# Will this change to a Trainium2 kernel pass its check?

The kernel runs 3 model parts in a row (gemma1b, dsv2, olmo1) on the 8 cores of one Trainium2 chip. It is written with Tile and Bass and kept as a source tree under src/, which a build step joins into one file. The check builds it, runs it in the instruction-level simulator with the race detector on, and compares the outputs with a reference. The source before the change passes.

## The change

~~~diff
--- a/src/common/stream.py
+++ b/src/common/stream.py
@@ -5,13 +5,19 @@
     def __init__(self, k, depth=16):
         self.k, self.depth, self.count = k, depth, 0
         self.ring = [k.tc.alloc_semaphore(f"stream{i}") for i in range(depth)]
-    def load(self, out, in_, after=(), run=None):
+        self.issued = []
+    def load(self, out, in_, after=(), run=None, ahead=None):
         sp = self.k.sp
         sp.wait(after)
         turn, slot = divmod(self.count, self.depth)
         self.count += 1
         if turn:
             sp.wait(Mark(self.ring[slot], 16 * turn))
+        if ahead:
+            sp.wait(self.issued[-ahead])
         sp.eng.dma_start(out=out, in_=in_, **({"max_dma_last_dim": run} if run else {})).then_inc(self.ring[slot], 16)
-        return Mark(self.ring[slot], 16 * (turn + 1))
+        self.issued.append(Mark(self.ring[slot], 16 * (turn + 1)))
+        return self.issued[-1]
+    def pieces(self, pairs, after=(), run=None, ahead=None):
+        return [self.load(out, in_, after, run, ahead) for out, in_ in pairs]
 
--- a/src/dsv2/inputs.py
+++ b/src/dsv2/inputs.py
@@ -12,13 +12,15 @@
     kv, raw = tiles(k.ins["dsv2_w_kv"], 0, 16), k.sb["d_wkv_raw"]
     k.m["d_wkv_raw"] = [k.stream.load(raw[:, :, 0:128], kv[:, :, bass.ds((k.sp_pid // 2) * 128, 128)], after),
                         k.stream.load(raw[:, :, 128:192], kv[:, :, 512:576])]
-def load_tiles(k, name, k0, k1, after=()):
+def load_tiles(k, name, k0, k1, after=(), ahead=None):
     out = {"w_q": "d_wq_raw", "w_lift": "d_lift", "w_o": "d_wo"}[name]
-    k.m.setdefault(("loaded", out), []).append(k.stream.load(k.sb[out][:, k0:k1, :], tiles(k.ins[f"dsv2_{name}"], k0, k1), after))
-def load_up(k, name, k0, after=()):
-    k1 = k0 + 4
-    out = k.sb[f"d_{name}"][:, FF * k0 : FF * k1].rearrange("p (k c) -> p k c", c=FF)
-    k.m.setdefault(f"d_{name}", []).append(k.stream.load(out, tiles(k.ins[f"dsv2_w_{name}"], k0, k1), after))
+    step = 4 if ahead else k1 - k0
+    pairs = [(k.sb[out][:, i : i + step, :], tiles(k.ins[f"dsv2_{name}"], i, i + step)) for i in range(k0, k1, step)]
+    k.m.setdefault(("loaded", out), []).append(k.stream.pieces(pairs, after, ahead=ahead))
+def load_up(k, name, after=(), ahead=None):
+    out = k.sb[f"d_{name}"][:, 0 : 16 * FF].rearrange("p (k c) -> p k c", c=FF)
+    src = tiles(k.ins[f"dsv2_w_{name}"], 0, 16)
+    k.m[f"d_{name}"] = k.stream.pieces([(out[:, i, :], src[:, i, :]) for i in range(16)], after, ahead=ahead)
 def pad(k, after):
     k.pool.wait(after)
     for name in ("d_gate", "d_up"):
@@ -27,9 +29,11 @@
     for rows in (slice(32, 64), slice(64, 128)):
         k.pool.wait(k.pool.last)
         k.m["d_down zeros"] = k.pool.done(k.nc.gpsimd.memset(k.sb["d_down"][rows, 5, :], 0.0))
-def load_down(k, hidden, after):
-    for j in hidden:
+def load_down(k, after, ahead=None):
+    pairs = []
+    for j in range(6):
         rows = 128 if j < 5 else HIDDEN[5][1]
-        src = k.ins["dsv2_w_down"][128 * j : 128 * j + rows, :]
-        k.m.setdefault("d_down", []).append(k.stream.load(k.sb["d_down"][0:rows, j, :], src, [after, k.m["folded"], k.m["d_down zeros"]], run=1024))
+        for cols in (slice(0, 1024), slice(1024, 2048)):
+            pairs.append((k.sb["d_down"][0:rows, j, cols], k.ins["dsv2_w_down"][128 * j : 128 * j + rows, cols]))
+    k.m["d_down"] = k.stream.pieces(pairs, [after, k.m["folded"], k.m["d_down zeros"]], run=1024, ahead=ahead)
 
--- a/src/phases/dsv2.py
+++ b/src/phases/dsv2.py
@@ -15,18 +15,11 @@
     lift.values(k, g, d)
     lift.scale_keys(k, g, 0, a)
     lift.scale_keys(k, g, 1, b)
-def stream_for_mlp(k, part):
-    if part == 0:
-        inputs.load_up(k, "gate", 0, [k.m["y", 0].ready, k.m["x1", 2], k.m["y_attn", 1]])
-        inputs.load_up(k, "gate", 4, k.m["y", 1].ready)
-        inputs.load_up(k, "gate", 8, k.m["yr", 1].ready)
-    elif part == 1:
-        inputs.load_tiles(k, "w_o", 0, 16, k.m["kvT", 0].ready)
-        for name, k0 in (("gate", 12), ("up", 0), ("up", 4), ("up", 8)):
-            inputs.load_up(k, name, k0)
-        inputs.load_up(k, "up", 12, k.m["d_mix", 0])
-    else:
-        inputs.load_down(k, range(6), k.m["xg", 0])
+def stream_for_mlp(k):
+    inputs.load_up(k, "gate", [k.m["x1", 2], k.m["y_attn", 1]], 3)
+    inputs.load_tiles(k, "w_o", 0, 16, ahead=2)
+    inputs.load_up(k, "up", ahead=3)
+    inputs.load_down(k, (), 2)
 def first_half(k):
     project.latents(k, 0, 4)
     late_end(k)
@@ -53,7 +46,6 @@
     attend.scores(k, 1, 0, 4)
     attend.scores(k, 1, 1, 5)
     out.send(k, 0, 2)
-    stream_for_mlp(k, 2)
     finish.spread_rows(k, 1)
     mlp.zero_rows(k)
     attend.softmax(k, 1, (4, 5))
@@ -66,8 +58,7 @@
     attend.mix(k, 1, 0, 0)
     attend.mix(k, 1, 1, 1)
 def dsv2_attention(k):
-    stream_for_mlp(k, 0)
+    stream_for_mlp(k)
     first_half(k)
-    stream_for_mlp(k, 1)
     second_half(k)
 
--- a/src/phases/mlp.py
+++ b/src/phases/mlp.py
@@ -1,4 +1,5 @@
 from src.common import act_tables
+from src.common.warm import warm
 from src.dsv2 import fold
 from src.dsv2 import inputs as d_inputs
 from src.gemma1b import attend, finish, inputs, mlp, out
@@ -45,10 +46,11 @@
         if n > 2:
             fold.fold_tile(k, "wq", n - 3)
     d_inputs.zero_down(k)
-    late(k, 0)
+    warm(k, 6, 6)
     finish.start(k, 0, 7)
     fold.fold_tile(k, "wq", 3)
     finish.end(k, 0, 4)
+    late(k, 0)
     late(k, 1)
     finish.send(k, 0, 5)
     fold.fold_tile(k, "wq", 4)
~~~

## Review

The diff drops waits on y, yr, kvT, d_mix and xg from the weight loads and puts all of these loads ahead of first_half. In src/phases/dsv2.py, around the hunks, which calls run between the old places of the loads, and what stands before dsv2_attention?

~~~text
$ cat -n src/phases/dsv2.py | sed -n '1,75p'
1	from src.dsv2 import attend, inputs, lift, mlp, out, project
2	from src.gemma1b import finish
3	from src.gemma1b import mlp as g_mlp
4	from src.phases.mlp import gemma1b_down, late_end
5	def queries(k, g, banks):
6	    for part, bank in zip((2, 0, 1), banks):
7	        project.query_tile(k, g, part, bank)
8	    project.rotate_queries(k, g, banks[0])
9	def lift_half(k, g, banks):
10	    a, b, c, d = banks
11	    lift.latent_squares(k, g)
12	    lift.keys(k, g, 0, a)
13	    lift.keys(k, g, 1, b)
14	    lift.latent_scales(k, g, c)
15	    lift.values(k, g, d)
16	    lift.scale_keys(k, g, 0, a)
17	    lift.scale_keys(k, g, 1, b)
18	def stream_for_mlp(k, part):
19	    if part == 0:
20	        inputs.load_up(k, "gate", 0, [k.m["y", 0].ready, k.m["x1", 2], k.m["y_attn", 1]])
21	        inputs.load_up(k, "gate", 4, k.m["y", 1].ready)
22	        inputs.load_up(k, "gate", 8, k.m["yr", 1].ready)
23	    elif part == 1:
24	        inputs.load_tiles(k, "w_o", 0, 16, k.m["kvT", 0].ready)
25	        for name, k0 in (("gate", 12), ("up", 0), ("up", 4), ("up", 8)):
26	            inputs.load_up(k, name, k0)
27	        inputs.load_up(k, "up", 12, k.m["d_mix", 0])
28	    else:
29	        inputs.load_down(k, range(6), k.m["xg", 0])
30	def first_half(k):
31	    project.latents(k, 0, 4)
32	    late_end(k)
33	    project.rotate_keys(k, 0, 5)
34	    queries(k, 0, (5, 6, 7))
35	    g_mlp.late_product(k, 2)
36	    lift_half(k, 0, (4, 5, 2, 3))
37	    project.latents(k, 1, 0)
38	    attend.scores(k, 0, 0, 6)
39	    attend.scores(k, 0, 1, 7)
40	    attend.softmax(k, 0, (6, 7))
41	    project.rotate_keys(k, 1, 1)
42	    queries(k, 1, (5, 0, 1))
43	    attend.turn_probs(k, 0, 0, 2)
44	    attend.turn_probs(k, 0, 1, 3)
45	    attend.mix(k, 0, 0, 6)
46	    attend.mix(k, 0, 1, 7)
47	    finish.spread_rows(k, 0)
48	def second_half(k):
49	    gemma1b_down(k, 2)
50	    lift_half(k, 1, (4, 5, 0, 1))
51	    out.w_o(k, 0, 3)
52	    out.residual(k, 0, 3)
53	    attend.scores(k, 1, 0, 4)
54	    attend.scores(k, 1, 1, 5)
55	    out.send(k, 0, 2)
56	    stream_for_mlp(k, 2)
57	    finish.spread_rows(k, 1)
58	    mlp.zero_rows(k)
59	    attend.softmax(k, 1, (4, 5))
60	    finish.turn_all_rows(k, 0, (0, 1))
61	    finish.start(k, 2, 6)
62	    finish.turn_all_rows(k, 1, (2, 3))
63	    finish.end(k, 2, 7)
64	    attend.turn_probs(k, 1, 0, 2)
65	    attend.turn_probs(k, 1, 1, 3)
66	    attend.mix(k, 1, 0, 0)
67	    attend.mix(k, 1, 1, 1)
68	def dsv2_attention(k):
69	    stream_for_mlp(k, 0)
70	    first_half(k)
71	    stream_for_mlp(k, 1)
72	    second_half(k)
~~~

Lines 31 to 47 stand between the first three gate loads and the w_o load, and lines 49 to 55 before load_down; what precedes dsv2_attention was not shown. The tiles written early are d_gate, d_up, d_wo and d_down, named in the diff. Where is each placed, read and written in src/?

~~~text
$ grep -rnE 'd_gate|d_up|d_wo\b|d_down|"gate"|"up"|k\.m\["y|k\.m\["yr|d_wq_raw|d_lift"' src
src/olmo1/inputs.py:14:def load_wo(k, after):
src/olmo1/project.py:14:    k.m["y1T"] = k.exchange.gather(k.sb["y1T"][:].rearrange("p r m t -> p r (m t)"), k.sb["y1_first"][:].rearrange("p m t -> p (m t)"), "R p f -> S p R f",
src/olmo1/project.py:15:                                     after=[k.m["y1 first"]])
src/olmo1/project.py:18:    mean, t = column_sums(k, bank, [y[:, j, :] for j in range(16)], sb["over2048"][:], [k.m["y1T"], k.m["over2048"]])
src/olmo1/project.py:19:    k.dve.wait(k.m["y1T"], t)
src/olmo1/project.py:46:    dve.wait(k.m["o_qkv"], k.m["o_scale"], k.m["y0 read"])
src/olmo1/out.py:11:    k.m["y2b"] = k.banks.free[bank] = tt(k.dve, y2[:], out, sb["y1b"][:, :, 0:48], ALU.add)
src/olmo1/out.py:14:    k.pe.wait(k.m["y2b"], k.banks.free[bank])
src/gemma1b/inputs.py:38:def load_up(k, name, part, k0, k1, after=()):
src/gemma1b/inputs.py:42:def load_down(k, k0, k1, after=()):
src/gemma1b/mlp.py:50:    k.m["y part", g, c] = e
src/gemma1b/mlp.py:53:        k.m["y", g] = k.exchange.scatter(sb[f"y_dst{g}"][:], src[:], "R (S t) c -> S (R t) c", after=[k.m["y part", g, i] for i in range(3)])
src/gemma1b/mlp.py:56:    k.pe.wait(k.m["y", g], k.m["sum8"], k.banks.free[bank])
src/gemma1b/finish.py:17:    k.m["y0b", g] = tt(k.dve, y, yg, sb["x1"][:, :, own(g)], ALU.add)
src/gemma1b/finish.py:19:        k.m["y0 sq", g] = squares(k, y, k.m["y0b", g], sq)
src/gemma1b/finish.py:23:    ready = [k.m["y0 sq", g], k.m["twos"]]
src/gemma1b/finish.py:26:    k.m["yr", g] = k.exchange.gather(sb[f"yr{g}"].bitcast(I32)[:].rearrange("p r a b -> p r (a b)"), src.bitcast(I32)[:].rearrange("p a b -> p (a b)"),
src/gemma1b/finish.py:27:                                      "R p f -> S p R f", after=[a, k.m["y0b", g]])
src/gemma1b/finish.py:39:    k.pool.wait(k.m["yr", g], k.m["up done", 2], k.pool.last)
src/gemma1b/finish.py:41:    k.m["y0 side", g] = copy(k.pool, out, k.sb[f"yr{g}"][:, :, 0:9, :])
src/gemma1b/finish.py:44:    k.pe.wait(k.m["y0 side", g])
src/gemma1b/finish.py:50:    k.pe.wait(k.m["y0b", g])
src/gemma1b/finish.py:53:    k.m["y0 read"] = k.m["rows", "y0_2"].read
src/gemma1b/out.py:26:    k.m["y_attn", a] = t
src/gemma1b/out.py:48:    sq = [squares(k, y[:, i], k.m["y_attn", a], _natural(sb["nsq"][:, :, cols], count)[:, i]) for i in range(count)]
src/phases/last.py:42:        inputs.load_values(k, part, k.m["y0 read"])
src/phases/last.py:43:    inputs.load_wo(k, k.m["d_mix", 1].read)
src/phases/mlp.py:7:    inputs.load_up(k, "w_up", 1, 0, 9, k.m["hT", 0])
src/phases/mlp.py:10:    inputs.load_down(k, 0, 3)
src/phases/mlp.py:11:    inputs.load_down(k, 3, 7)
src/phases/mlp.py:42:    d_inputs.pad(k, [k.m["x1", 2], k.m["y_attn", 1]])
src/phases/attention.py:26:        inputs.load_up(k, "w_gate", 0, k0, k0 + 3)
src/phases/attention.py:29:        inputs.load_up(k, "w_up", 0, k0, k0 + 3)
src/phases/attention.py:120:    inputs.load_up(k, "w_up", 0, 6, 9, k.m["w parts", 0].ready)
src/phases/attention.py:121:    inputs.load_up(k, "w_gate", 1, 0, 9)
src/phases/dsv2.py:20:        inputs.load_up(k, "gate", 0, [k.m["y", 0].ready, k.m["x1", 2], k.m["y_attn", 1]])
src/phases/dsv2.py:21:        inputs.load_up(k, "gate", 4, k.m["y", 1].ready)
src/phases/dsv2.py:22:        inputs.load_up(k, "gate", 8, k.m["yr", 1].ready)
src/phases/dsv2.py:25:        for name, k0 in (("gate", 12), ("up", 0), ("up", 4), ("up", 8)):
src/phases/dsv2.py:26:            inputs.load_up(k, name, k0)
(74 lines in all)
~~~

The output was cut at 40 of 74 lines and did not show the placement, but printed the pad call at src/phases/mlp.py:42 and the readers of k.m["yr", g] in src/gemma1b/finish.py. Where does src/dsv2 place, read and write d_gate, d_up, d_wo and d_down?

~~~text
$ grep -rnE 'd_gate|d_up|d_wo|d_down|FF\b' src/dsv2
src/dsv2/config.py:1:TOKENS, D, FF = 256, 2048, 684
src/dsv2/config.py:5:HIDDEN = [(128 * j, min(128, FF - 128 * j)) for j in range(6)]
src/dsv2/config.py:6:PAD = 128 * 6 - FF
src/dsv2/inputs.py:5:from src.dsv2.config import FF, HIDDEN, PAD
src/dsv2/inputs.py:16:    out = {"w_q": "d_wq_raw", "w_lift": "d_lift", "w_o": "d_wo"}[name]
src/dsv2/inputs.py:18:def load_up(k, name, k0, after=()):
src/dsv2/inputs.py:20:    out = k.sb[f"d_{name}"][:, FF * k0 : FF * k1].rearrange("p (k c) -> p k c", c=FF)
src/dsv2/inputs.py:24:    for name in ("d_gate", "d_up"):
src/dsv2/inputs.py:25:        k.m["d_pad"] = k.pool.done(k.nc.gpsimd.memset(k.sb[name][:, 16 * FF : 16 * FF + PAD], 0.0))
src/dsv2/inputs.py:29:        k.m["d_down zeros"] = k.pool.done(k.nc.gpsimd.memset(k.sb["d_down"][rows, 5, :], 0.0))
src/dsv2/inputs.py:30:def load_down(k, hidden, after):
src/dsv2/inputs.py:34:        k.m.setdefault("d_down", []).append(k.stream.load(k.sb["d_down"][0:rows, j, :], src, [after, k.m["folded"], k.m["d_down zeros"]], run=1024))
src/dsv2/mlp.py:3:from src.dsv2.config import EACH, FF, GROUPS, HIDDEN
src/dsv2/mlp.py:8:        t = mm(k, k.banks.acc(bank, 128, EACH), k.sb[w][:, FF * kt + h0 : FF * kt + h0 + 128], k.sb[f"xg{g}"][:, kt // 2, 128 * (kt % 2) : 128 * (kt % 2) + 128],
src/dsv2/mlp.py:17:    return [_product(k, g, j, w, bank) for w, bank in zip(("d_gate", "d_up"), banks)]
src/dsv2/mlp.py:40:    k.pe.wait(k.m["d_down"], k.m["d_hid", g], k.banks.free[bank])
src/dsv2/mlp.py:44:            t = mm(k, y[:, s, :], sb["d_down"][:, j, 128 * m : 128 * m + 128], sb[f"d_hid{g}"][:, j, :], j == 0, j == 5, mark=j == 5)
src/dsv2/plan.py:2:from src.dsv2.config import EACH, FF, GROUPS, PAD
src/dsv2/plan.py:5:    row("C", 0, ("d_wq", [128, 9, 384], BF), ("d_wkv", [128, 9, 192], BF), ("d_lift", [128, 4, 512], BF), ("d_wo", [128, 16, 256], BF),
src/dsv2/plan.py:6:        ("d_down", [128, 6, 2048], BF))
src/dsv2/plan.py:8:    assert at <= k.sb.at["d_down"] + 5 * 4096
src/dsv2/plan.py:9:    row("A", 0, ("d_gate", [128, 16 * FF + PAD], BF), ("d_up", [128, 16 * FF + PAD], BF))
src/dsv2/out.py:10:    k.pe.wait(k.m["d_mix", g], k.m["loaded", "d_wo"], k.banks.free[bank])
src/dsv2/out.py:13:            k.m["d_out", g] = mm(k, k.banks.acc(bank, 128, 128, 128 * m), sb["d_wo"][:, j, 128 * m : 128 * m + 128],
~~~

The printed line src/phases/mlp.py:42 calls pad, and the hunk of that file moves late(k, 0). What does src/phases/mlp.py do before dsv2_attention, and which loads are issued there?

~~~text
$ cat -n src/phases/mlp.py | sed -n '1,70p'
1	from src.common import act_tables
2	from src.dsv2 import fold
3	from src.dsv2 import inputs as d_inputs
4	from src.gemma1b import attend, finish, inputs, mlp, out
5	UP = ((0, 2), (1, 3))
6	def stream_for_dsv2(k):
7	    inputs.load_up(k, "w_up", 1, 0, 9, k.m["hT", 0])
8	    d_inputs.load_kv(k)
9	    d_inputs.load_tiles(k, "w_lift", 0, 4)
10	    inputs.load_down(k, 0, 3)
11	    inputs.load_down(k, 3, 7)
12	    d_inputs.load_tiles(k, "w_q", 0, 16, [k.m["head scale", "q", 1], k.m["xo"]])
13	def gemma1b_down(k, g, banks=(0, 1, 2)):
14	    for c in range(3):
15	        mlp.down_part(k, g, c, banks[c], c == 1)
16	def beside_up(k, n):
17	    return {
18	        0: [lambda: attend.turn_probs(k, 1, 4), lambda: attend.mix(k, 1, 5)],
19	        1: [lambda: out.partial(k, 1, (6, 7, 5))],
20	        2: [lambda: fold.turn_tables(k, 4)],
21	        9: [lambda: out.late_residual(k, 0, 4, 5)],
22	        11: [lambda: out.late_residual(k, 1, 4, 5)],
23	        12: [lambda: out.late_residual(k, 2, 4, 5)],
24	        13: [lambda: out.late_residual(k, 3, 4, 5)],
25	    }.get(n, []) + {
26	        7: [lambda: fold.fold_tile(k, "wkv", 0), lambda: fold.fold_tile(k, "wkv", 1)],
27	        8: [lambda: fold.fold_tile(k, "wkv", 2), lambda: fold.fold_tile(k, "wkv", 3)],
28	        9: [lambda: fold.fold_tile(k, "wkv", 4), lambda: fold.fold_lift(k, 0)],
29	        10: [lambda: fold.fold_tile(k, "wkv", 5), lambda: fold.fold_lift(k, 1)],
30	        11: [lambda: fold.fold_tile(k, "wkv", 6), lambda: fold.fold_lift(k, 2)],
31	        12: [lambda: fold.fold_tile(k, "wkv", 7), lambda: fold.fold_lift(k, 3)],
32	        13: [lambda: fold.fold_tile(k, "wkv", 8)],
33	    }.get(n, [])
34	def late(k, j):
35	    mlp.late_tile(k, 2, j, UP[j % 2])
36	def gemma1b_mlp(k):
37	    for n, (g, j) in enumerate([(g, j) for js in (range(4), range(4, 7)) for g in (0, 1) for j in js]):
38	        mlp.up_tile(k, g, j, UP[j % 2])
39	        for step in beside_up(k, n):
40	            step()
41	    act_tables.use(k, "exp")
42	    d_inputs.pad(k, [k.m["x1", 2], k.m["y_attn", 1]])
43	    for n, bank in enumerate((4, 5, 6, 7, 4, 5)):
44	        mlp.down_part(k, n // 3, n % 3, bank, n % 3 == 1)
45	        if n > 2:
46	            fold.fold_tile(k, "wq", n - 3)
47	    d_inputs.zero_down(k)
48	    late(k, 0)
49	    finish.start(k, 0, 7)
50	    fold.fold_tile(k, "wq", 3)
51	    finish.end(k, 0, 4)
52	    late(k, 1)
53	    finish.send(k, 0, 5)
54	    fold.fold_tile(k, "wq", 4)
55	    late(k, 2)
56	    finish.start(k, 1, 6)
57	    fold.fold_tile(k, "wq", 5)
58	    finish.end(k, 1, 7)
59	    fold.fold_tile(k, "wq", 6)
60	    late(k, 3)
61	    finish.send(k, 1, 4)
62	    for j in (7, 8):
63	        fold.fold_tile(k, "wq", j)
64	def late_end(k):
65	    act_tables.use(k, "gelu")
66	    for j in (4, 5, 6):
67	        late(k, j)
68	    mlp.late_gelu(k, 2)
69	    act_tables.use(k, "exp")
~~~

The grep put d_gate and d_up from offset 0 in region A, and d_wo and d_down in region C, at src/dsv2/plan.py:5-9. File src/phases/mlp.py showed late tiles, finish.start, finish.send and wq folds still ahead. Which tiles of the dsv2 layer share these two regions?

~~~text
$ cat -n src/dsv2/plan.py | sed -n '1,40p'
1	from src.common.kit import BF, F32
2	from src.dsv2.config import EACH, FF, GROUPS, PAD
3	def place(k):
4	    row = k.sb.row
5	    row("C", 0, ("d_wq", [128, 9, 384], BF), ("d_wkv", [128, 9, 192], BF), ("d_lift", [128, 4, 512], BF), ("d_wo", [128, 16, 256], BF),
6	        ("d_down", [128, 6, 2048], BF))
7	    at = row("C", 24704, ("d_wq_raw", [128, 16, 384], BF), ("d_wkv_raw", [128, 16, 192], BF))
8	    assert at <= k.sb.at["d_down"] + 5 * 4096
9	    row("A", 0, ("d_gate", [128, 16 * FF + PAD], BF), ("d_up", [128, 16 * FF + PAD], BF))
10	    at = row("D", 43712, *((f"yr{h}", [128, 8, 11, 16], BF) for h in (0, 1)),
11	             *((f"kvT{h}", [128, 512], BF) for h in (0, 1)), *((f"kv_src{h}", [128, 64], BF) for h in (0, 1)),
12	             *((f"k_raw{h}", [128, 128], BF) for h in (0, 1)))
13	    at = row("D", at, ("qn", [128, 2, 256], BF), ("q_raw", [128, 256], BF), ("q_rot", [128, 256], BF), ("d_t1", [128, 128], F32),
14	        ("d_t2", [128, 128], F32), ("d_cosT", [128, 256], BF), ("d_sinT", [128, 256], BF), ("d_mix_src", [128, 2, 128], BF),
15	        ("k_rot", [128, 256], BF), ("kn", [128, 2, 256], BF), ("fold", [128, 384], F32))
16	    assert k.sb.at["fold"] == 58304 and at <= 60096
17	    row("D", 56768, ("fold2", [128, 384], F32))
18	    row("D", 60096, ("x2", [128, 2, 256], F32))
19	    row("D", 0, ("lat_sq0", [128, 4, 128], BF), ("lat_r0", [128, 128], F32), ("d_prob0", [128, 2, 128], F32), ("d_probn0", [128, 2, 128], BF),
20	        ("d_probT0", [128, 2, 128], BF), ("d_v", [128, 2, 256], BF), ("d_mix0", [128, 8, 2, 128], BF))
21	    row("D", 8704, ("lat_sq1", [128, 4, 128], BF), ("lat_r1", [128, 128], F32), ("d_probn1", [128, 2, 256], BF), ("d_probT1", [128, 2, 256], BF))
22	    row("D", 13312, ("d_mix1", [128, 8, 2, 128], BF))
23	    row("D", 17408, ("xg1", [128, 8, 258], BF), ("d_prob1", [128, 2, 256], F32))
24	    row("D", 27136, ("xg0", [128, 8, 258], BF), ("xg_src", [128, 2, 258], BF))
25	    row("D", 2560, ("x2_sq", [128, 2, 256], BF))
26	    row("D", 0, ("r2", [128, 256], F32), ("d_a", [128, 6, EACH], BF))
27	    row("D", 3584, ("y1_tok", [128, 2, 256], BF), *((f"d_hid{g}", [128, 6, EACH], BF) for g in range(GROUPS)), ("y1b", [128, 2, 256], BF))
28	    row("D", 8704, *((f"d_y_src{g}", [128, 8, 2, EACH], BF) for g in range(GROUPS)))
29	    for g, place_ in enumerate((21536, 32768)):
30	        row("D", place_, (f"d_y_dst{g}", [128, 8, 2, EACH], BF))
~~~

The same printed lines use row("A", ...) and row("C", ...), so earlier tenants must be placed by like calls. Which gemma1b and other tiles lie in regions A and C, at which offsets?

~~~text
$ grep -rnE 'row\("|def row|"[A-Z]", |def place|\.at\[' src
src/olmo1/plan.py:2:def place(k):
src/olmo1/plan.py:4:    row("B", 0, ("o_kT", [128, 96, 128], BF), ("o_w", [128, 3, 16, 256], BF))
src/olmo1/plan.py:5:    at = row("C", 0, ("o_v0", [128, 64, 128], BF), ("o_c", [128, 16, 48], BF), ("o_sq", [128, 16, 48], BF), ("o_mix", [128, 8, 2, 48], BF))
src/olmo1/plan.py:7:    row("A", 44160, ("y1T", [128, 8, 2, 48], BF))
src/olmo1/plan.py:8:    row("D", 46016, ("y1_first", [128, 2, 48], BF))
src/olmo1/plan.py:9:    row("D", 36864, ("o_v1", [128, 16, 128], BF))
src/olmo1/plan.py:10:    at = row("D", 46272, ("o_v2", [128, 16, 128], BF), ("o_wo", [128, 16, 256], BF))
src/olmo1/plan.py:12:    at = row("D", 40960, ("o_e", [96, 128], F32), ("o_p", [96, 128], BF), ("o_pT", [128, 96], BF), ("o_qk", [128, 4, 48], BF),
src/olmo1/plan.py:15:    row("D", 25632, ("o_cg", [128, 16, 48], BF))
src/olmo1/plan.py:16:    row("D", 31232, ("o_s", [128, 96], F32))
src/olmo1/out.py:12:def rows(k, bank):
src/gemma1b/plan.py:4:def place(k):
src/gemma1b/plan.py:6:    row("A", 0, ("x_tok", [128, 3, 1152], BF), ("xT", [128, 9, 384], BF), ("w_k", [128, 9, 256], BF), ("w_v", [128, 9, 256], BF),
src/gemma1b/plan.py:9:    row("B", 0, ("w_gate", [128, KT * FF + PAD], BF), ("w_up", [128, KT * FF + PAD], BF), ("w_down", [128, 7, 1152], BF))
src/gemma1b/plan.py:10:    row("B", 24576, *((f"y0_side{g}", [128, KT, 128], BF) for g in (0, 1)))
src/gemma1b/plan.py:11:    row("D", 43712, ("y0_rows0", [128, 1152], BF))
src/gemma1b/plan.py:12:    row("D", 58560, ("y0_rows1", [128, 768], BF))
src/gemma1b/plan.py:13:    row("D", 59840, ("pairs", [128, 64], BF), ("pairs8", [64, 32], BF))
src/gemma1b/plan.py:15:    row("C", 22656, ("junk", [128, 3, 1152], BF), ("x48", [48, 1152], BF))
src/gemma1b/plan.py:16:    at = row("D", 0, ("mask", [128, 2, 384], BF), ("cos", [128, 3, 128], BF), ("sin", [128, 3, 128], BF), ("head_gains", [1, 512], BF),
src/gemma1b/plan.py:21:    at = row("D", at, ("mixT", [128, 2, 192], BF), ("cos_q", [128, 2, 128], BF), ("sin_q", [128, 2, 128], BF))
src/gemma1b/plan.py:23:    at = row("D", 32768, ("xo", [128, KT, OWN], BF), ("x1", [128, KT, OWN], F32), ("nsq", [128, KT, OWN], BF), ("yg", [128, KT, OWN], F32))
src/gemma1b/plan.py:25:        at = row("D", at, (f"h_src{g}", [128, KT, EACH], BF), (f"yr_src{g}", [128, KT + 2, EACH], BF))
src/gemma1b/plan.py:26:    at = row("D", at, ("y0_tok", [16, 1152], BF))
src/gemma1b/plan.py:29:        row("D", BLOCK * g + 4096, (f"y_src{g}", [128, 1152], BF), (f"y_dst{g}", [128, 1152], BF))
src/gemma1b/plan.py:30:    row("D", BLOCK * 2, ("hT2", [128, 8, KT, EACH], BF), ("hid2", [128, 7, 128], BF), ("gate2", [128, 7, 128], BF))
src/gemma1b/plan.py:31:    at = row("D", 43712, *((f"hT{g}", [128, 8, KT, EACH], BF) for g in (0, 1)), *((f"hid{g}", [128, 7, 128], BF) for g in (0, 1)),
src/common/arena.py:18:        self.at[name], self.bytes[name] = at, (start + at, start + at + size)
src/common/arena.py:28:    def row(self, zone, at, *items):
src/common/ops.py:27:def rowmax(k, out, a):
src/common/softmax.py:3:def row_softmax(k, name, parts, scale):
src/dsv2/rows.py:2:def rows(k, tile, bank, tiles=(0, 1)):
src/dsv2/plan.py:3:def place(k):
src/dsv2/plan.py:5:    row("C", 0, ("d_wq", [128, 9, 384], BF), ("d_wkv", [128, 9, 192], BF), ("d_lift", [128, 4, 512], BF), ("d_wo", [128, 16, 256], BF),
src/dsv2/plan.py:7:    at = row("C", 24704, ("d_wq_raw", [128, 16, 384], BF), ("d_wkv_raw", [128, 16, 192], BF))
src/dsv2/plan.py:8:    assert at <= k.sb.at["d_down"] + 5 * 4096
src/dsv2/plan.py:9:    row("A", 0, ("d_gate", [128, 16 * FF + PAD], BF), ("d_up", [128, 16 * FF + PAD], BF))
src/dsv2/plan.py:10:    at = row("D", 43712, *((f"yr{h}", [128, 8, 11, 16], BF) for h in (0, 1)),
src/dsv2/plan.py:13:    at = row("D", at, ("qn", [128, 2, 256], BF), ("q_raw", [128, 256], BF), ("q_rot", [128, 256], BF), ("d_t1", [128, 128], F32),
src/dsv2/plan.py:16:    assert k.sb.at["fold"] == 58304 and at <= 60096
(53 lines in all)
~~~

The dsv2 plan gives d_wo at C 14464 (6912 + 3456 + 4096) and d_down at 22656, over the raw weights from 24704; d_gate starts at A 0. The grep put x_tok, xT, w_k and w_v at A 0 and junk at C 22656. What else of gemma1b lies in A and C, up to which byte?

~~~text
$ cat -n src/gemma1b/plan.py | sed -n '1,40p'
1	from src.common.kit import BF, F32
2	from src.gemma1b.config import EACH, FF, GROUPS, KT, OWN, PAD
3	BLOCK = 8704
4	def place(k):
5	    row = k.sb.row
6	    row("A", 0, ("x_tok", [128, 3, 1152], BF), ("xT", [128, 9, 384], BF), ("w_k", [128, 9, 256], BF), ("w_v", [128, 9, 256], BF),
7	        ("w_q", [128, 9, 256], BF), ("w_o", [128, 2, 1152], BF),
8	        *((f"w_{way}{a}", [128 - 64 * a, 1152], BF) for way in ("src", "dst") for a in (0, 1)))
9	    row("B", 0, ("w_gate", [128, KT * FF + PAD], BF), ("w_up", [128, KT * FF + PAD], BF), ("w_down", [128, 7, 1152], BF))
10	    row("B", 24576, *((f"y0_side{g}", [128, KT, 128], BF) for g in (0, 1)))
11	    row("D", 43712, ("y0_rows0", [128, 1152], BF))
12	    row("D", 58560, ("y0_rows1", [128, 768], BF))
13	    row("D", 59840, ("pairs", [128, 64], BF), ("pairs8", [64, 32], BF))
14	    k.sb.tiny("y0_rows2", [128, 384], BF)
15	    row("C", 22656, ("junk", [128, 3, 1152], BF), ("x48", [48, 1152], BF))
16	    at = row("D", 0, ("mask", [128, 2, 384], BF), ("cos", [128, 3, 128], BF), ("sin", [128, 3, 128], BF), ("head_gains", [1, 512], BF),
17	             ("ck", [128, 3, 256], F32), ("sk", [128, 3, 256], F32), ("cq", [128, 2, 256], F32), ("sq", [128, 2, 256], F32),
18	             ("kT", [128, 2, 384], BF), ("qT", [128, 2, 192], BF), ("v", [128, 3, 256], BF), ("t1", [128, 2, 256], F32),
19	             ("t2", [128, 2, 256], F32), ("kr", [128, 3, 256], BF), ("prob", [128, 2, 384], F32), ("probn", [128, 2, 384], BF),
20	             ("probT", [128, 3, 192], BF))
21	    at = row("D", at, ("mixT", [128, 2, 192], BF), ("cos_q", [128, 2, 128], BF), ("sin_q", [128, 2, 128], BF))
22	    assert at <= 32768
23	    at = row("D", 32768, ("xo", [128, KT, OWN], BF), ("x1", [128, KT, OWN], F32), ("nsq", [128, KT, OWN], BF), ("yg", [128, KT, OWN], F32))
24	    for g in range(GROUPS):
25	        at = row("D", at, (f"h_src{g}", [128, KT, EACH], BF), (f"yr_src{g}", [128, KT + 2, EACH], BF))
26	    at = row("D", at, ("y0_tok", [16, 1152], BF))
27	    assert at <= 43712
28	    for g in range(GROUPS):
29	        row("D", BLOCK * g + 4096, (f"y_src{g}", [128, 1152], BF), (f"y_dst{g}", [128, 1152], BF))
30	    row("D", BLOCK * 2, ("hT2", [128, 8, KT, EACH], BF), ("hid2", [128, 7, 128], BF), ("gate2", [128, 7, 128], BF))
31	    at = row("D", 43712, *((f"hT{g}", [128, 8, KT, EACH], BF) for g in (0, 1)), *((f"hid{g}", [128, 7, 128], BF) for g in (0, 1)),
32	             ("act1", [128, 2, 128], BF))
33	    assert at <= 58304
~~~

By sizes, w_v ends at A 23040, w_q 27648, w_o 32256, w_src0 34560, w_src1 36864, w_dst0 39168, w_dst1 41472; d_gate covers 0 to 22056. One hazard is a w_src or w_dst still in transit. A separate hazard is the added warm and junk. Where do warm and junk stand in src?

~~~text
$ grep -rnE 'warm|junk|x48|def wait|def flat|def done|\.sp\b|nc\.sync' src
src/main.py:28:    store = lambda out, in_: nc.sync.dma_start(out=out, in_=in_, cond=k.sp_pid == 0, max_dma_last_dim=2304)
src/gemma1b/inputs.py:33:def load_x48(k):
src/gemma1b/inputs.py:34:    x, x48 = k.ins["gemma1b_x"], k.sb["x48"]
src/gemma1b/inputs.py:35:    k.m["x48"] = [k.stream.load(x48[16 * g : 16 * g + 16, :], x[bass.ds(k.sp_pid * 16 + 128 * g, 16), :]) for g in range(GROUPS)]
src/gemma1b/turn_x.py:39:    k.act.wait(k.m["x"][i], k.m["junk"] if i == 2 else None)
src/gemma1b/turn_x.py:40:    k.m["x_ssq", i] = activate(k, sb["junk"][:, i, :], sb["x_tok"][:, i, :], ACT.Square, accum=sb["x_ssq"][:, i : i + 1])
src/gemma1b/turn_x.py:69:    k.pe.wait(k.m["x48"], k.banks.free[bank])
src/gemma1b/turn_x.py:71:        t = turn(k, k.banks.turn(bank, 128, OWN, OWN * kt), k.sb["x48"][:, 128 * kt : 128 * kt + 128], k.c["ident"][0:48, 0:48], mark=kt == KT - 1)
src/gemma1b/plan.py:15:    row("C", 22656, ("junk", [128, 3, 1152], BF), ("x48", [48, 1152], BF))
src/gemma1b/qkv.py:38:    k.act.wait(k.m["proj", what, i], k.m.get("junk"))
src/gemma1b/qkv.py:39:    a = k.m["junk"] = activate(k, sb["junk"][0:n, 2, 0:256], src, ACT.Square, accum=ssq)
src/phases/last.py:2:from src.common.warm import warm
src/phases/last.py:69:        k.finished.output(k.sp, name)
src/phases/last.py:79:    warm(k, 3, 4)
src/phases/attention.py:2:from src.common.warm import warm
src/phases/attention.py:27:    inputs.load_x48(k)
src/phases/attention.py:36:    warm(k, 8, 5)
src/phases/attention.py:61:    warm(k, 4, 6)
src/phases/attention.py:77:    warm(k, 4, 3)
src/phases/attention.py:81:    warm(k, 2, 2)
src/phases/attention.py:115:    warm(k, 4, 2)
src/common/finished.py:4:        self.lanes = (k.pe, k.act, k.dve, k.pool, k.sp)
src/common/finished.py:13:    def done(self):
src/common/warm.py:2:def warm(k, n, bank):
src/common/kit.py:22:        self.sp = Lane(tc, nc.sync, "sp")
src/common/kit.py:33:        self.sp_pid, self.pool_pid = nc.sync.partition_id(), nc.gpsimd.partition_id()
src/common/stream.py:9:        sp = self.k.sp
src/common/lanes.py:9:    def done(self, inst):
src/common/lanes.py:14:    def wait(self, *marks):
src/common/lanes.py:22:def flat(marks):
~~~

Lines src/gemma1b/mlp.py:53 and finish.py:26 name k.exchange.scatter and gather. In src/common/exchange.py, does the mark of a transfer cover the core's own sends as well as its receipts, and which engine issues them?

~~~text
$ cat -n src/common/exchange.py | sed -n '1,60p'
1	from concourse import mybir
2	from src.common.lanes import Mark
3	F32 = mybir.dt.float32
4	class Exchange:
5	    def __init__(self, k):
6	        self.k, self.sends = k, 0
7	        self.all_read = []
8	    def _send(self, after, out, in_, **word):
9	        pool = self.k.pool
10	        pool.wait(after)
11	        n, self.sends = self.sends, self.sends + 1
12	        arrived, read = self.k.tc.alloc_semaphore(f"arrived{n}"), self.k.tc.alloc_semaphore(f"read{n}")
13	        trigger = pool.eng.remote_dma_broadcast_einops(out, in_, remote_sem=arrived, local_sem=read, **word)
14	        mark = Mark(arrived, trigger.ins.remote_sem_inc())
15	        mark.read = Mark(read, pool.eng.remote_dma_broadcast_local_sem_inc)
16	        mark.ready = after
17	        self.all_read.append(mark.read)
18	        return mark
19	    def prime(self):
20	        sb = self.k.sb
21	        if "prime_src" not in sb.tensors:
22	            self.k.m["prime_src"] = self.k.pool.done(self.k.nc.gpsimd.memset(sb.tiny("prime_src", [128, 2], F32)[:], 0.0))
23	        landing = sb.tiny(f"prime{self.sends}", [128, 8, 2], F32)
24	        self.all_read.append(self.gather(landing[:], sb["prime_src"][:], "R p c -> S p R c", after=[self.k.m["prime_src"]]))
25	    def gather(self, out, in_, word=None, after=()):
26	        return self._send(after, out, in_, repeat=word or "R p f -> S R p f")
27	    def scatter(self, out, in_, word, after=()):
28	        return self._send(after, out, in_, rearrange=word)
~~~

Line src/gemma1b/out.py:26 sets k.m["y_attn", a], one of the two waits that the new gate load keeps. Which steps stand between w_src, w_dst and that mark, and does x1 2 stand behind the send as well?

~~~text
$ cat -n src/gemma1b/out.py | sed -n '1,60p'
1	from src.common.kit import ALU, F32
2	from src.common.norms import over_tiles, over_tokens, pooled_end, pooled_start, squares, token_scale
3	from src.common.ops import act_copy, copy, mm, tt
4	from src.gemma1b.attend import ROWS
5	from src.gemma1b.config import D, EACH, KT, OWN
6	def partial(k, a, banks):
7	    sb, n, src = k.sb, ROWS[a], k.sb[f"w_src{a}"]
8	    k.pe.wait(k.m["mixT", a], k.m["w_o"])
9	    parts = []
10	    for c, bank in enumerate(banks):
11	        k.pe.wait(k.banks.free[bank])
12	        cols, y = slice(384 * c, 384 * c + 384), k.banks.acc(bank, n, 384)
13	        for half in (0, 1):
14	            t = mm(k, y, sb["mixT"][:, half, 128 * a : 128 * a + n], sb["w_o"][:, half, cols], half == 0, half == 1, mark=half == 1)
15	        lane = k.act if c == 1 else k.dve
16	        lane.wait(t)
17	        e = k.banks.free[bank] = act_copy(k, src[:, cols], y) if c == 1 else copy(k.dve, src[:, cols], y)
18	        parts.append(e)
19	    k.m["w parts", a] = k.exchange.scatter(sb[f"w_dst{a}"][:], src[:], "R (S q) c -> S (R q) c", after=parts)
20	def over_heads(k, a, bank):
21	    k.pe.wait(k.m["w parts", a], k.m["heads16"], k.m["heads8"], k.banks.free[bank])
22	    n = ROWS[a] // 8
23	    out = k.banks.acc(bank, 128, 2 * KT * n).rearrange("p (r k t) -> p k r t", r=2, k=KT)
24	    for m in range(KT):
25	        t = mm(k, out[:, m], k.sb[f"w_dst{a}"][:, 128 * m : 128 * m + 128], k.sb["heads8" if a else "heads16"][:], True, True, mark=m == KT - 1)
26	    k.m["y_attn", a] = t
27	def own(g):
28	    return slice(EACH * g, EACH * g + EACH)
29	def norm_room(k, g):
30	    return k.sb["nsq"][:, :, own(g)], k.sb["yg"][:, :, own(g)]
31	def norm_start(k, g, y, ready, gain):
32	    sq, yg = norm_room(k, g)
33	    a = k.m["norm sq", g] = squares(k, y, ready, sq)
34	    k.dve.wait(a, k.m["gains"])
35	    k.m["norm gained", g] = tt(k.dve, yg, y, over_tokens(gain, EACH), ALU.mult)
36	    return k.m["norm gained", g]
37	def norm_end(k, g, bank):
38	    (sq, yg), scale = norm_room(k, g), k.sb["n_scale"][:, own(g)]
39	    c = token_scale(k, sq, k.m["norm sq", g], scale, D, bank)
40	    k.dve.wait(k.m["norm gained", g], c)
41	    return tt(k.dve, yg, yg, over_tiles(scale, KT), ALU.mult)
42	def _natural(x, count):
43	    return x.rearrange("p k (g t r) -> p g k t r", g=count, r=2)
44	def _gain_first(k, a, y_bank):
45	    sb, first, count = k.sb, 2 * a, 2 - a
46	    cols = slice(EACH * first, EACH * (first + count))
47	    y = k.banks.acc(y_bank, 128, 2 * KT * 8 * count).rearrange("p (r k g t) -> p g k t r", r=2, k=KT, g=count)
48	    sq = [squares(k, y[:, i], k.m["y_attn", a], _natural(sb["nsq"][:, :, cols], count)[:, i]) for i in range(count)]
49	    gain = k.g["g_a2"].unsqueeze(2).unsqueeze(3).to_broadcast([128, KT, EACH // 2, 2])
50	    k.dve.wait(sq, k.m["gains"])
51	    for i in range(count):
52	        out = _natural(sb["yg"][:, :, cols], count)[:, i]
53	        k.m["norm gained", first + i] = k.banks.free[y_bank] = tt(k.dve, out, y[:, i], gain, ALU.mult)
54	    return sq, cols
55	def first_norm(k, y_bank, bank):
56	    sq, cols = _gain_first(k, 0, y_bank)
57	    scale = k.sb.tiny("n_scale", [128, OWN], F32)[:, cols]
58	    k.m["scale1"] = token_scale(k, k.sb["nsq"][:, :, cols], sq, scale, D, bank)
59	def second_start(k, g, scale=None, ready=None):
60	    sb, t, (_, yg) = k.sb, own(g), norm_room(k, g)
~~~

In exchange.py mark.ready is only the sender's inputs, mark.read the completed read of the source, and the mark itself arrival; of the transfer's marks, y_attn 1 waits on the arrival at w_dst1 and not on the read. A core may therefore still be sending w_src1 (A 34560 to 36864). Which lines wait for that read directly, or for a peer's hT that implies it?

~~~text
$ grep -rnE 'w parts|\.read\b|m\["hT"|m\["x1"|m\["folded"\]|all_read' src
src/gemma1b/mlp.py:7:        pe.wait(k.m["hT", g], k.m[w, int(j > 3)], k.m["pad"], k.banks.free[bank])
src/gemma1b/mlp.py:20:        k.pe.wait(k.m["hT", g], k.banks.free[bank])
src/gemma1b/finish.py:53:    k.m["y0 read"] = k.m["rows", "y0_2"].read
src/gemma1b/out.py:19:    k.m["w parts", a] = k.exchange.scatter(sb[f"w_dst{a}"][:], src[:], "R (S q) c -> S (R q) c", after=parts)
src/gemma1b/out.py:21:    k.pe.wait(k.m["w parts", a], k.m["heads16"], k.m["heads8"], k.banks.free[bank])
src/gemma1b/out.py:64:    b = k.m["x1", g] = tt(k.dve, sb["x1"][:, :, t], yg, sb["xo"][:, :, t], ALU.add)
src/gemma1b/out.py:69:    k.m["x1 sq", g] = squares(k, k.sb["x1"][:, :, own(g)], k.m["x1", g], norm_room(k, g)[0])
src/gemma1b/out.py:75:    k.m["hT", g] = k.exchange.gather(k.sb[f"hT{g}"][:], k.sb[f"h_src{g}"][:], "R p k t -> S p R k t", after=[k.m["h", g], *after])
src/phases/last.py:43:    inputs.load_wo(k, k.m["d_mix", 1].read)
src/phases/last.py:84:    k.pool.wait(k.exchange.all_read)
src/phases/mlp.py:7:    inputs.load_up(k, "w_up", 1, 0, 9, k.m["hT", 0])
src/phases/mlp.py:42:    d_inputs.pad(k, [k.m["x1", 2], k.m["y_attn", 1]])
src/phases/attention.py:113:    out.send(k, 1, [k.m["hT", 0]])
src/phases/attention.py:120:    inputs.load_up(k, "w_up", 0, 6, 9, k.m["w parts", 0].ready)
src/phases/dsv2.py:20:        inputs.load_up(k, "gate", 0, [k.m["y", 0].ready, k.m["x1", 2], k.m["y_attn", 1]])
src/schedule.py:11:    k.pool.wait(k.exchange.all_read)
src/common/exchange.py:7:        self.all_read = []
src/common/exchange.py:15:        mark.read = Mark(read, pool.eng.remote_dma_broadcast_local_sem_inc)
src/common/exchange.py:17:        self.all_read.append(mark.read)
src/common/exchange.py:24:        self.all_read.append(self.gather(landing[:], sb["prime_src"][:], "R p c -> S p R c", after=[self.k.m["prime_src"]]))
src/dsv2/inputs.py:34:        k.m.setdefault("d_down", []).append(k.stream.load(k.sb["d_down"][0:rows, j, :], src, [after, k.m["folded"], k.m["d_down zeros"]], run=1024))
src/dsv2/fold.py:22:    k.m["folded"] = k.m["folded", room] = k.m[f"d_{what}"] = a
src/dsv2/attend.py:13:    k.act.wait(k.m["y", 2].read if g else None)
src/dsv2/attend.py:29:    k.act.wait(t, k.m["d_mix", 0].read if g else None)
~~~

The earlier grep named src/common/warm.py:2 but not its body, and the change adds warm(k, 6, 6) ahead of finish.start on bank 7. Which operand and bank does warm touch, and what does it wait for?

~~~text
$ cat -n src/common/warm.py | sed -n '1,20p'
1	from src.common.ops import mm
2	def warm(k, n, bank):
3	    k.pe.wait(k.m["ones"], k.banks.free[bank])
4	    ones = k.sb["ones"][:]
5	    for _ in range(n):
6	        t = mm(k, k.banks.acc(bank, 128, 512), ones, ones.unsqueeze(1).to_broadcast([128, 4, 128]), True, True, mark=_ == n - 1)
7	    k.banks.free[bank] = t
~~~

No line found makes the stream wait for the read of w_src1: the .read waits by name are for y 2, d_mix 0, d_mix 1 and the y0_2 rows, and all_read is waited on in last.py:84 and schedule.py:11. Warm writes its bank after banks.free and reads ones, not junk. The question now is whether the up load over w_src1 is reported as a race.

## Verdict

1. The change issues the gate, w_o, up and down loads before first_half; their waits shrink to x1 2, y_attn 1, earlier loads and, for d_down, folded and its zeros.
2. d_up covers w_src1 at 34560 to 36864, about k tiles 9 and 10 (1368 bytes each).
3. out.py:19 scatters w_src1. By exchange.py:14-16 arrival and the source's read have separate semaphores; y_attn 1 follows arrival at w_dst1 (out.py:21). Arrival of peers' slices does not show that this core's sends have been read. x1 2 is local arithmetic (out.py:64).
4. Before, up came after w_o, which waited on kvT 0.ready. That likely follows PE's late tiles, whose wait on hT 2 (mlp.py:20) implies that peers had received the w_src1 slices. This wait is gone, and no wait on hT 2 or on w parts 1 .read stands on the stream. hT 0 (phases/mlp.py:7) covers w_src0 only.
5. w_dst1 is closed by y_attn 1. d_down over the raw weights is closed by folded. warm reads ones and waits for its bank.
6. Open: flattening of nested marks (lanes.py:22, body unread), bank order of the moved late tile, and the previous tenant of d_wo; these weigh less.
7. Weightiest: the up load writes w_src1 with nothing ordering it after the send's read. Outcome: data race.

Forecast: data race.

## The check

~~~text
tile_stack_gemma1b_dsv2_olmo1.py: 47 modules, 1888 lines
E   concourse.bass_interp.WorkerRaceCondition: Worker process crashed during simulation: 1 (exit code 1), 2 (exit code 1), 3 (exit code 1), 4 (exit code 1), 5 (exit code 1), 6 (exit code 1), 7 (exit code 1), 8 (exit code 1)
E   Worker 1 raised bass_rust.RaceCondition: Single-core race (core 0)
E   WRITE(timed_kernel/d_up_169) without proper synchronization with prior op READ(timed_kernel/w_src1_101) that updates read4 to 16, but this WRITE only waited on read4 >= 0. The prior op reads the source of core 0's remote-DMA group 4: 4 of 8 directions arrived; core 0 semaphore 144: arrival value 2, this WRITE is ordered after 16; core 4 semaphore 144: arrival value 10, this WRITE is ordered after 0; core 3 semaphore 144: arrival value 10, this WRITE is ordered after 0; core 6 semaphore 144: arrival value 10, this WRITE is ordered after 0 (semaphore values counted in increments since the start of the program). The current op is SDMA packets on HWDGE queue of SP (qSPDynamicHW) engines 0,1,2,3,4,5,6,7,8,9,10,11,12,13,14,15 (#50 on engine 0).
E   Prior Instruction I-954 :  PL RemoteDMABroadcastHostgenTriggerAnt wait:S[lane_act]>=56 out=[dt.bfloat16@timed_kernel/w_dst1_103_set:[[1152, 64], [1, 1152]]] in=[dt.bfloat16@timed_kernel/w_src1_101_set:[[1152, 64], [1, 1152]]] contiguous_bytes=2304 remote_sem=144 remote_sem_name=arrived4 local_sem_update=SyncUpdate(sync_type='semaphore', id=145, ant_name='read4', update_mode='sem-add-imm', update_value=16, update_reg=None) src_stride_d=2097152 src_stride_i=262144 src_stride_j=0 dst_stride_s=2097152 dst_stride_i=262144 dst_stride_j=0 dim_i=8 dim_j=1 dst_shared=False cce=0 cce_dtype=0 replica_group_size=8 port_peer_only=False  layer=timed_kernel
E   Current Instruction I-1759 :  SP DMACopy wait:S[stream15]>=48 out=[dt.bfloat16@timed_kernel/d_up_169_set+6156:[[11028, 128], [1, 684]]] in=[dt.bfloat16@dsv2_w_up_set+787968:[[684, 128], [1, 684]]] queue=qSPDynamicHW mode=Copy oob_is_err=True cce_op=AluOpType.bypass single_packet=False ant_dge_precooked=True  update:S[stream2]+=16 layer=timed_kernel
E   Prior READ AP: PhysicalAccessPattern(ap=[[1152, 8], [1, 1152]], offset=0, dtype=dt.bfloat16, dynamic_ap_info=None, memref='timed_kernel/w_src1_101', memsetref='timed_kernel/w_src1_101_set', shape_register=None, bass_ap=None)
E   Current WRITE AP: PhysicalAccessPattern(ap=[[11028, 128], [1, 684]], offset=6156, dtype=dt.bfloat16, dynamic_ap_info=None, memref='timed_kernel/d_up_169', memsetref='timed_kernel/d_up_169_set', shape_register=None, bass_ap=None)
E   Shadow view of prior READ:608
E   Shadow view of current WRITE:937
E   Prior Instruction Traceback:
E     File "test_sim_stack_gemma1b_dsv2_olmo1.py", line 1161, in test_tile_stack_gemma1b_dsv2_olmo1
E       _rtest()
E     File "test_sim_stack_gemma1b_dsv2_olmo1.py", line 867, in test_tile_stack_gemma1b_dsv2_olmo1
E       _ret = tile_stack_gemma1b_dsv2_olmo1_kernel(tc, ins, outs)
E     File "src/main.py:26, in tile_stack_gemma1b_dsv2_olmo1_kernel
E       schedule__run(k)
E     File "src/schedule.py:5, in schedule__run
E       phases_mlp__gemma1b_mlp(k)
E     File "src/phases/mlp.py:41, in phases_mlp__gemma1b_mlp
E       step()
E     File "src/phases/mlp.py:20, in <lambda>
E     File "src/gemma1b/out.py:19, in gemma1b_out__partial
E       k.m["w parts", a] = k.exchange.scatter(sb[f"w_dst{a}"][:], src[:], "R (S q) c -> S (R q) c", after=parts)
E     File "src/common/exchange.py:28, in scatter
E       return self._send(after, out, in_, rearrange=word)
E     File "src/common/exchange.py:13, in _send
E       trigger = pool.eng.remote_dma_broadcast_einops(out, in_, remote_sem=arrived, local_sem=read, **word)
E     File "concourse/bass.py", line 830, in remote_dma_broadcast_einops
E   Current Instruction Traceback:
E     File "test_sim_stack_gemma1b_dsv2_olmo1.py", line 1161, in test_tile_stack_gemma1b_dsv2_olmo1
E       _rtest()
E     File "test_sim_stack_gemma1b_dsv2_olmo1.py", line 867, in test_tile_stack_gemma1b_dsv2_olmo1
E       _ret = tile_stack_gemma1b_dsv2_olmo1_kernel(tc, ins, outs)
E     File "src/main.py:26, in tile_stack_gemma1b_dsv2_olmo1_kernel
E       schedule__run(k)
E     File "src/schedule.py:6, in schedule__run
E       phases_dsv2__dsv2_attention(k)
E     File "src/phases/dsv2.py:61, in phases_dsv2__dsv2_attention
E       phases_dsv2__stream_for_mlp(k)
...
E     File "src/common/stream.py:18, in load
E       sp.eng.dma_start(out=out, in_=in_, **({"max_dma_last_dim": run} if run else {})).then_inc(self.ring[slot], 16)
E   caused by RuntimeError: in instruction I-1759: OpDebugInfo(OpDebugInfoData { op_name: None, tensorizer_id: None, filename: Some("tile_stack_gemma1b_dsv2_olmo1.py"), lineno: Some(153), bass_funcname: Some("common_stream__Stream.load"), kernel_name: Some("test_tile_stack_gemma1b_dsv2_olmo1:timed_kernel"), 
E   (The other workers' errors are in this exception's `raised`, and on stderr.)
1 failed
~~~

## Finding the cause

The answer is yes: DMA I-1759 writes d_up from element 6156, k tile 9, while group 4 may still read w_src1, with read4 waited to 0. A wait on w parts 1 .read would be passed through sp.wait. Does the lane class flatten nested marks, and does it keep or drop a wait on such a semaphore?

~~~text
$ cat -n src/common/lanes.py | sed -n '1,40p'
1	class Mark:
2	    def __init__(self, sem, value):
3	        self.sem, self.value = sem, value
4	class Lane:
5	    def __init__(self, tc, eng, name):
6	        self.eng, self.name = eng, name
7	        self.sem = tc.alloc_semaphore(f"lane_{name}")
8	        self.count, self.seen = 0, {}
9	    def done(self, inst):
10	        inst.then_inc(self.sem, 1)
11	        self.count += 1
12	        self.last = Mark(self.sem, self.count)
13	        return self.last
14	    def wait(self, *marks):
15	        want = {}
16	        for m in flat(marks):
17	            if m.value > max(want.get(id(m.sem), (0,))[0], self.seen.get(id(m.sem), 0)):
18	                want[id(m.sem)] = (m.value, m.sem)
19	        for key, (value, sem) in want.items():
20	            self.eng.wait_ge(sem, value)
21	            self.seen[key] = value
22	def flat(marks):
23	    for m in marks:
24	        if m is None:
25	            continue
26	        if isinstance(m, (list, tuple)):
27	            yield from flat(m)
28	        else:
29	            yield m
~~~

The earlier grep showed load_values and load_wo in src/phases/last.py:42-43. Those loads follow the dsv2 loads on the stream; which waits of their own do they name?

~~~text
$ cat -n src/phases/last.py | sed -n '1,60p'
1	from src.common import act_tables
2	from src.common.warm import warm
3	from src.dsv2 import mlp, out, rows
4	from src.gemma1b import finish
5	from src.olmo1 import attend, inputs, project
6	from src.olmo1 import out as o_out
7	from src.phases.keys import turn_keys
8	from src.phases.mlp import UP
9	def dsv2_mlp_and_olmo1(k):
10	    up = lambda g, j: mlp.up_tile(k, g, j, UP[j % 2])
11	    def down(g, *quads, banks=(0, 1, 2, 3)):
12	        for n in quads:
13	            mlp.down(k, g, n // 2, n % 2, banks[n], n % 2 == 1)
14	    def first_tile(g, bank):
15	        ready = mlp.up_products(k, g, 0, UP[0])
16	        out.end_scales(k, g, bank)
17	        mlp.up_scale(k, g, 0, UP[0], ready)
18	    act_tables.use(k, "silu")
19	    out.start_scales(k, 0)
20	    first_tile(0, 5)
21	    for n in range(3):
22	        inputs.load_keys(k, n, k.m["up done", 2])
23	    for j in range(1, 5):
24	        up(0, j)
25	    out.w_o(k, 1, 4)
26	    out.residual(k, 1, 4)
27	    up(0, 5)
28	    out.send(k, 1, 5)
29	    for i in range(3):
30	        inputs.load_projection(k, i, [k.m["rows", "y0_0"], k.m["rows", "y0_1"], k.m["down 1", 2]])
31	    for part in (0, 1):
32	        inputs.load_values(k, part, [k.m["query", 1, 1], k.m["kn", 1, 1], k.m["d_v", 1]])
33	    for part in (2, 3):
34	        inputs.load_values(k, part, k.m["d_out", 1])
35	    mlp.silu(k, 0)
36	    mlp.product(k, 0)
37	    project.prepare(k)
38	    finish.turn_rows(k, 2, (6, 7))
39	    turn_keys(k, (4, 5), 0, 1, on_act=True)
40	    down(0, 0, 1, 2, 3, banks=(6, 7, 4, 5))
41	    for part in (4, 5):
42	        inputs.load_values(k, part, k.m["y0 read"])
43	    inputs.load_wo(k, k.m["d_mix", 1].read)
44	    turn_keys(k, (4, 5), 2, 3)
45	    out.start_scales(k, 1)
46	    turn_keys(k, (7, 4), 4, 5, on_act=True)
47	    first_tile(1, 6)
48	    up(1, 1), up(1, 2)
49	    turn_keys(k, (5,), 6)
50	    mlp.finish(k, 0, 7)
51	    project.send(k)
52	    up(1, 3)
53	    turn_keys(k, (4, 5), 7)
54	    up(1, 4), up(1, 5)
55	    mlp.silu(k, 1)
56	    turn_keys(k, (4, 5), 8, 9)
57	    mlp.product(k, 1)
58	    act_tables.use(k, "exp")
59	    turn_keys(k, (6, 7), 10, 11)
60	    rows.rows(k, 0, 5)
~~~

The printed calls load_values and load_wo in last.py belong to src/olmo1/inputs.py, whose line 14 the first grep showed. Which tiles do its loads write, with which waits?

~~~text
$ cat -n src/olmo1/inputs.py | sed -n '1,50p'
1	from src.common.stream import tiles
2	def _slots(cache, first, count):
3	    return cache[first // 2 : (first + count) // 2].rearrange("b h s e -> s (b h) e")
4	def load_keys(k, n, after=()):
5	    rows = k.ins["olmo1_k_past"][16 * n : 16 * n + 16].rearrange("b h s e -> (b h s) e").rearrange("(g p i) e -> p g (i e)", p=128, i=8)
6	    out = k.sb["o_kT"][:, 32 * n : 32 * n + 32, :].rearrange("p (g i) e -> p g (i e)", g=4)
7	    k.m["keys", n] = k.stream.load(out, rows, after)
8	def load_projection(k, i, after):
9	    w = k.ins[f"olmo1_w_{'qkv'[i]}"]
10	    k.m["o_w", i] = [k.stream.load(k.sb["o_w"][:, i, k0 : k0 + 8], tiles(w, k0, k0 + 8), after) for k0 in (0, 8)]
11	def load_values(k, part, after=()):
12	    out = k.sb["o_v0"][:, 16 * part : 16 * part + 16, :] if part < 4 else k.sb[f"o_v{part - 3}"][:]
13	    k.m["o_v", part] = k.stream.load(out, _slots(k.ins["olmo1_v_past"], 16 * part, 16), after)
14	def load_wo(k, after):
15	    k.m["o_wo"] = k.stream.load(k.sb["o_wo"][:], tiles(k.ins["olmo1_w_o"], 0, 16), after)
~~~

The grep for row calls named the olmo1 plan's placements in part. At which bytes do the olmo1 tiles lie in B, C and D?

~~~text
$ cat -n src/olmo1/plan.py | sed -n '1,30p'
1	from src.common.kit import BF, F32
2	def place(k):
3	    row = k.sb.row
4	    row("B", 0, ("o_kT", [128, 96, 128], BF), ("o_w", [128, 3, 16, 256], BF))
5	    at = row("C", 0, ("o_v0", [128, 64, 128], BF), ("o_c", [128, 16, 48], BF), ("o_sq", [128, 16, 48], BF), ("o_mix", [128, 8, 2, 48], BF))
6	    assert at <= 22656
7	    row("A", 44160, ("y1T", [128, 8, 2, 48], BF))
8	    row("D", 46016, ("y1_first", [128, 2, 48], BF))
9	    row("D", 36864, ("o_v1", [128, 16, 128], BF))
10	    at = row("D", 46272, ("o_v2", [128, 16, 128], BF), ("o_wo", [128, 16, 256], BF))
11	    assert at == 58560
12	    at = row("D", 40960, ("o_e", [96, 128], F32), ("o_p", [96, 128], BF), ("o_pT", [128, 96], BF), ("o_qk", [128, 4, 48], BF),
13	             ("o_vT", [128, 96], F32), ("o_q", [128, 96], BF), ("o_qxk", [128, 96], F32))
14	    assert at <= 43712
15	    row("D", 25632, ("o_cg", [128, 16, 48], BF))
16	    row("D", 31232, ("o_s", [128, 96], F32))
~~~

Lane.wait flattens nested marks and emits a wait_ge unless a wait at least as high on that semaphore was already made, so a .read mark can be passed to the stream. The values, projection and output loads of last.py name waits of their own; whether those suffice was not shown. Does the check pass with the send's read waited on before the up load?

The race detector names I-1759, the SP write of d_up at element offset 6156, k tile 9, against I-954, the scatter of w_src1 from src/gemma1b/out.py:19. The write was ordered after read4 >= 0, while the finished read sets read4 to 16. In src/dsv2/plan.py:9 d_up covers w_src1 at 34560 to 36864. The waits x1 2 and y_attn 1 stand behind the arrival of the peers' slices in w_dst1, which does not show that this core's sends to its peers have been read. The old up load stood behind kvT 0.ready, likely after the first late tiles, whose PE wait on hT 2 likely implied those sends. The line of the change that set it off is inputs.load_up(k, "up", ahead=3), issued before first_half without any such wait.

~~~diff
--- a/src/phases/dsv2.py
+++ b/src/phases/dsv2.py
@@ -18,7 +18,7 @@
 def stream_for_mlp(k):
     inputs.load_up(k, "gate", [k.m["x1", 2], k.m["y_attn", 1]], 3)
     inputs.load_tiles(k, "w_o", 0, 16, ahead=2)
-    inputs.load_up(k, "up", ahead=3)
+    inputs.load_up(k, "up", k.m["w parts", 1].read, 3)
     inputs.load_down(k, (), 2)
 def first_half(k):
     project.latents(k, 0, 4)
~~~

The race of d_up with w_src1 should be gone, since each up piece follows read4 >= 16, and the send was triggered long before, so no new cycle arises. The check likely passes; the remaining risk is a later load that had relied on the removed wait on xg 0.

~~~text
tile_stack_gemma1b_dsv2_olmo1.py: 47 modules, 1888 lines
Relative error of output 0 in the simulator: 5.175e-03
Relative error of output 1 in the simulator: 6.809e-03
Relative error of output 2 in the simulator: 7.753e-03
1 passed
~~~

## Why

The change fails with a data race. In src/dsv2/plan.py:9, d_up lies over w_src1 of src/gemma1b/plan.py:6-8. The scatter at src/gemma1b/out.py:19 reads w_src1, and src/common/exchange.py gives its arrival and its source read separate semaphores. The new up load was issued before first_half without a wait for that read. RaceCondition named the write of d_up, k tile 9, against it: ordered after read4 >= 0, where the read brings read4 to 16. Adding k.m["w parts", 1].read to the up load, the single edit, made the check pass. The runs do not isolate which wait had ordered this write before the change.

In these runs, the d_up load moved ahead of first_half raced with the send still reading w_src1, and held once it waited for that send's read.

Read before the verdict: src/phases/dsv2.py:1-75, src/phases/mlp.py:1-70, src/dsv2/plan.py:1-40, src/gemma1b/plan.py:1-40, src/common/exchange.py:1-60, src/gemma1b/out.py:1-60, src/common/warm.py:1-20.
